# Will this change to a Trainium2 kernel pass its check?

The kernel runs 3 model parts in a row (ditxl, bertb, codegen350) on the 8 cores of one Trainium2 chip. It is written with Tile and Bass and kept as a source tree under src/, which a build step joins into one file. The check builds it, runs it in the instruction-level simulator with the race detector on, and compares the outputs with a reference. The source before the change passes.

## The change

~~~diff
--- a/src/bertb/layer.py
+++ b/src/bertb/layer.py
@@ -5,7 +5,7 @@
 from src.bertb.plan import BANKS
 from src.codegen350 import loads as codegen, prep
 AF = mybir.ActivationFunctionType
-SENDS = 13
+SENDS = 10
 PE = "S0 S1 S2 S3 T0 S4 T1 S5 T2 X0 T3 T4 T5 X1"
 DVE = "S0 S1 S2 T0 S3 T1 S4 T2 S5 T3 X0 T4 T5 X1"
 def run(c):
--- a/src/bertb/qkv.py
+++ b/src/bertb/qkv.py
@@ -58,7 +58,10 @@
     a, s, g = c.a, c.s, c.pool
     g.memset(a["bqT"][:], 0.0)
     g.memset(a["bv"][:, :, E : E + 1], 1.0).then_inc(s.b_pool, 1)
+    g.wait_ge(s.f_dve, 3)
+    exchange.credit(c, s.rx_free)
     g.wait_ge(s.bq_dve, 2)
+    g.wait_ge(s.rx_free, exchange.CREDITS)
     exchange.gather(c, a["bkT_all"][:], a["bkT"][:], s.rx_k)
     g.wait_ge(s.bq_dve, 4)
     g.wait_ge(s.b_pool, 1)
--- a/src/codegen350/layer.py
+++ b/src/codegen350/layer.py
@@ -3,7 +3,8 @@
 from src.codegen350 import attn, loads, mlp, qkv
 from src.common.blocks import preload
 AF = mybir.ActivationFunctionType
-SENDS = 17
+CREDITS = 2
+SENDS = 14
 def run(c):
     loads.rows(c)
     bertb.y_send(c)
@@ -11,6 +12,7 @@
     mlp.rows_pool(c)
     mlp.send_slice(c)
     c.pool.wait_ge(c.s.tx, SENDS * c.pool.remote_dma_broadcast_local_sem_inc)
+    c.pool.wait_ge(c.s.tx_credit, CREDITS * 16)
     qkv.pe(c)
     mlp.up_pe(c)
     attn.scores_pe(c)
--- a/src/common/exchange.py
+++ b/src/common/exchange.py
@@ -1,7 +1,10 @@
 PER_SEND = 16
+CREDITS = 16
 PER_SHARED = 32
-def send(c, out, src, rx, **how):
-    return c.pool.remote_dma_broadcast_einops(out, src, rx, c.s.tx, **how)
+def send(c, out, src, rx, tx=None, **how):
+    return c.pool.remote_dma_broadcast_einops(out, src, rx, tx or c.s.tx, **how)
+def credit(c, rx):
+    return c.pool.remote_sem_update_broadcast(rx, c.s.tx_credit)
 def gather(c, out, src, rx):
     return send(c, out, src, rx, repeat="R p f -> S p R f")
 def all_to_all(c, out, src, rx):
--- a/src/ditxl/layer.py
+++ b/src/ditxl/layer.py
@@ -7,8 +7,8 @@
 from src.ditxl import attn, gates, ln1, loads, mlp, mod, proj, qkv
 from src.ditxl.plan import BANKS
 AF = mybir.ActivationFunctionType
-SENDS = 10
-MLP_PE, MLP_DVE = "D0 D1 D2 U0 U1 W U2", "D0 D1 D2 U0 U1 U2"
+SENDS = 7
+MLP_PE, MLP_DVE = "D0 D1 U0 D2 U1 W U2", "D0 D1 U0 D2 U1 U2"
 ATTN_PE = "N0 N1 R0 N2 N3 R1 N4 N5 R2 M S0 S1 S2 T0 S3 T1 S4 T2 S5 T3 S6 T4 S7 T5 S8 X0 T6 S9 T7 S10 T8 S11 T9 T10 T11 X1"
 ATTN_ACT = "N0 N1 N2 N3 N4 N5 E0 E1 E2 E3 T2 E4 E5 E6 T5 E7 E8 E9 T8 E10 E11 T11"
 ATTN_DVE = "R0 R1 R2 M S0 S1 S2 T0 S3 T1 S4 S5 T3 S6 T4 S7 S8 X0 T6 S9 T7 S10 S11 T9 T10 X1 N"
@@ -37,6 +37,8 @@
     mlp.residual(c)
     mlp.down_send(c)
     c.pool.wait_ge(c.s.tx, SENDS * c.pool.remote_dma_broadcast_local_sem_inc)
+    for tx in (c.s.tx_rs1, c.s.tx_rs2):
+        c.pool.wait_ge(tx, c.pool.remote_dma_broadcast_local_sem_inc)
 def pe(c):
     mod.first_pe(c)
     mod.pack_pe(c)
--- a/src/ditxl/mlp.py
+++ b/src/ditxl/mlp.py
@@ -56,15 +56,22 @@
             last = c.pe.matmul(c.a.bank(DOWN[q % 6])[:, 0:CHUNK], hid, c.a["dw_down"][:, m, at(ORDER[i])], start=m == 0, stop=m == 4)
         last.then_inc(c.s.d_pe, 1)
 def down_out(c, i, odd):
+    if i == 2:
+        (c.act if odd else c.dve).wait_ge(c.s.tx_rs0, c.pool.remote_dma_broadcast_local_sem_inc)
     for q in range(6 * i + odd, 6 * i + 6, 2):
         (c.act if odd else c.dve).wait_ge(c.s.d_pe, q + 1)
-        out, ps = c.a["dsend"][:, q % 6, at(ORDER[i])], c.a.bank(DOWN[q % 6])[:, 0:CHUNK]
+        out, ps = c.a["dsend"][:, i % 2, q % 6, :], c.a.bank(DOWN[q % 6])[:, 0:CHUNK]
         (c.act.copy if odd else c.dve.tensor_copy)(out, ps).then_inc(c.s.d_act if odd else c.s.d_dve, 1)
 def down_send(c):
-    for i, rx in enumerate((c.s.rx_rs0, c.s.rx_rs1, c.s.rx_rs2)):
+    for i, (rx, tx) in enumerate(((c.s.rx_rs0, c.s.tx_rs0), (c.s.rx_rs1, c.s.tx_rs1), (c.s.rx_rs2, c.s.tx_rs2))):
+        if i == 2:
+            c.pool.wait_ge(c.s.f_pe, 1)
+            exchange.credit(c, c.s.rx_credit)
         c.pool.wait_ge(c.s.d_dve, 3 * i + 3)
         c.pool.wait_ge(c.s.d_act, 3 * i + 3)
-        exchange.send(c, c.a["drecv"][:, :, at(ORDER[i])], c.a["dsend"][:, :, at(ORDER[i])], rx, rearrange="R (S p) t f -> S (p t) R f")
+        if i == 2:
+            c.pool.wait_ge(c.s.rx_credit, exchange.CREDITS)
+        exchange.send(c, c.a["drecv"][:, :, i % 2, :], c.a["dsend"][:, i % 2], rx, tx, rearrange="R (S p) t f -> S (p t) R f")
 def pad(c):
     c.pool.drain()
     c.pool.memset(c.a["dw_down"][64:128, 4, :], 0.0).then_inc(c.s.d_pool, 1)
@@ -87,7 +94,7 @@
         c.pe.wait_ge(c.s.f_dve, 1)
     c.pe.wait_ge((c.s.rx_rs0, c.s.rx_rs1, c.s.rx_rs2)[i], exchange.PER_SEND)
     for r in range(8):
-        last = c.pe.matmul(c.a.bank(SUM[i])[0:MY_T, 0:CHUNK], c.a["id_b"][0:MY_T, 0:MY_T], c.a["drecv"][:, r, at(ORDER[i])], start=r == 0, stop=r == 7)
+        last = c.pe.matmul(c.a.bank(SUM[i])[0:MY_T, 0:CHUNK], c.a["id_b"][0:MY_T, 0:MY_T], c.a["drecv"][:, r, i % 2, :], start=r == 0, stop=r == 7)
     last.then_inc(c.s.f_pe, 1)
 def sum_dve(c, i):
     if i == 0:
--- a/src/ditxl/plan.py
+++ b/src/ditxl/plan.py
@@ -4,14 +4,13 @@
     "r1": [[("dw_mod", (128, 6 * D), BF), ("dw_mod16", (16, 6 * D), BF)]],
     "r2": [[("dx", (128, 6, D), BF), ("dhT", (128, KT, T), BF)]],
     "r3": [[("dw_qkv", (128, KT, 3, MY_E), BF)]],
-    "r4": [[("dw_o", (128, KT, D), BF)], [("drecv", (MY_T, 8, D), BF)]],
+    "r4": [[("dw_o", (128, KT, D), BF)], [("drecv", (MY_T, 8, 2, CHUNK), BF)]],
     "r5": [[("dw_up", (128, KT, HID), BF), ("dw_down", (128, 5, D), BF)]],
     "r6": [
         [("dqk_rows", (128, 6, 2 * MY_E), BF), ("dqk", (72, 2, 2, T), BF), ("dv", (128, 6, 2, E + 1), BF), ("dpT", (128, 2, 6, T), BF), ("dp", (128, 4, T), BF)],
-        [("dh2_all", (128, 8, KT * MY_T), BF), ("dhidT", (128, 5, T), BF), ("dsend", (128, 6, D), BF)],
+        [("dh2_all", (128, 8, KT * MY_T), BF), ("dhidT", (128, 5, T), BF), ("dsend", (128, 2, 6, CHUNK), BF)],
     ],
-    "kt": [[("dgap", (128, 2304), BF),
-            ("dgate2", (MY_T, D), F32), ("dgate5", (MY_T, D), F32), ("dx1", (MY_T, D), F32)]],
+    "kt": [[("dgate2", (MY_T, D), F32), ("dgate5", (MY_T, D), F32), ("dx1", (MY_T, D), F32)]],
     "act": [[
         ("dy", (MY_T, D), BF),
         ("dcond", (128, 2), BF), ("dtanh", (128, 2), F32), ("dsilu", (128, 2), BF),
~~~

## Review

The diff adds the semaphores tx_credit, tx_rs0 to tx_rs2, rx_free and rx_credit and changes three SENDS totals. This look, taken from those names, asks where they are declared, waited on, cleared or shared across src/.

~~~text
$ grep -rnE 'tx_credit|tx_rs|rx_free|rx_credit|SENDS|s\.tx\b|"tx|rx_rs|CREDITS|Sems|semaphore|sem_clear' src
src/ditxl/layer.py:10:SENDS = 10
src/ditxl/layer.py:39:    c.pool.wait_ge(c.s.tx, SENDS * c.pool.remote_dma_broadcast_local_sem_inc)
src/ditxl/mlp.py:64:    for i, rx in enumerate((c.s.rx_rs0, c.s.rx_rs1, c.s.rx_rs2)):
src/ditxl/mlp.py:88:    c.pe.wait_ge((c.s.rx_rs0, c.s.rx_rs1, c.s.rx_rs2)[i], exchange.PER_SEND)
src/common/order.py:20:class Sems:
src/common/order.py:24:        self.__dict__[name] = self.tc.alloc_semaphore(f"k_{name}", fresh=name.startswith("rx"))
src/common/order.py:30:        self.s = Sems(tc)
src/common/exchange.py:4:    return c.pool.remote_dma_broadcast_einops(out, src, rx, c.s.tx, **how)
src/bertb/layer.py:8:SENDS = 13
src/bertb/layer.py:24:    c.pool.wait_ge(c.s.tx, SENDS * c.pool.remote_dma_broadcast_local_sem_inc)
src/codegen350/layer.py:6:SENDS = 17
src/codegen350/layer.py:13:    c.pool.wait_ge(c.s.tx, SENDS * c.pool.remote_dma_broadcast_local_sem_inc)
~~~

The grep showed semaphores allocated lazily by name in src/common/order.py line 24, with fresh set for names beginning with rx, and no clears by those patterns. This look, from that line, asks how names, waits and layers are bound.

~~~text
$ cat -n src/common/order.py | sed -n '1,75p'
1	from contextlib import contextmanager
2	def steps(c, order, table):
3	    for step in order.split():
4	        f = table[step[0]]
5	        f(c, int(step[1:])) if step[1:] else f(c)
6	@contextmanager
7	def section(c, name, late=()):
8	    done = {}
9	    c.a.used.clear()
10	    with c.tc.tile_critical(name=name, done=done):
11	        yield
12	        for n, engine in (("pe", c.pe), ("act", c.act), ("dve", c.dve), ("pool", c.pool)):
13	            engine.drain().then_inc(getattr(c.s, f"end_{name}_{n}"), 1)
14	        late = {n: (sem, count) for sem, count, n in late}
15	        used = [t[:] for n, t in c.a.used.items() if n not in late] + [c.a.psum[:]]
16	        for n in ("pe", "act", "dve", "pool"):
17	            done[getattr(c.s, f"end_{name}_{n}"), 1] = used
18	        for n, key in late.items():
19	            done[key] = [c.a.made[n][:]]
20	class Sems:
21	    def __init__(self, tc):
22	        self.__dict__["tc"] = tc
23	    def __getattr__(self, name):
24	        self.__dict__[name] = self.tc.alloc_semaphore(f"k_{name}", fresh=name.startswith("rx"))
25	        return self.__dict__[name]
26	class Ctx:
27	    def __init__(self, tc, arena, ins):
28	        self.tc, self.nc, self.a, self.x = tc, tc.nc, arena, ins
29	        self.pe, self.act, self.dve, self.pool, self.sp = tc.nc.tensor, tc.nc.scalar, tc.nc.vector, tc.nc.gpsimd, tc.nc.sync
30	        self.s = Sems(tc)
31	        self.ring = [getattr(self.s, f"load{i}") for i in range(24)]
~~~

This look, from the hunk in src/ditxl/mlp.py, asks which engines write dsend and send it, and in what order.

~~~text
$ cat -n src/ditxl/mlp.py | sed -n '1,80p'
1	from concourse import mybir
2	from src.common import exchange
3	from src.common.arena import BF
4	from src.common.blocks import warm
5	from src.common.stream import landed, names
6	from src.ditxl.config import CHUNK, COL_UP, D, HT, KT, MY_T, T
7	from src.ditxl.loads import AT
8	from src.ditxl.plan import BANKS
9	ALU, AF = mybir.AluOpType, mybir.ActivationFunctionType
10	DOWN, SUM = BANKS["down"], BANKS["sum"]
11	ORDER = (2, 0, 1)
12	def at(n):
13	    return slice(CHUNK * n, CHUNK * n + CHUNK)
14	def up_pe(c):
15	    h2 = c.a["dh2_all"][:].rearrange("p r (k t) -> p r k t", k=KT)
16	    def product(n, k):
17	        m, half = divmod(n, 2)
18	        w = c.a["dw_up"][:, k, 128 * m : 128 * m + HT[m]]
19	        return c.pe.matmul(c.a.bank(BANKS["up"][n % 8])[0 : HT[m], 0:CHUNK], w, h2[:, 4 * half : 4 * half + 4, k, :], start=k == 0, stop=k == KT - 1)
20	    for n in names("w_up", 3):
21	        c.pe.wait_ge(*landed(c, AT[n]))
22	    c.pe.wait_ge(c.s.p_dve, 7)
23	    c.pe.wait_ge(c.s.p_act, 2)
24	    warm(c, 20, c.a["dw_up"][:, 0, 0:512], BANKS["wait"])
25	    for piece, rx in enumerate((c.s.rx_h2a, c.s.rx_h2b, c.s.rx_h2c)):
26	        c.pe.wait_ge(rx, exchange.PER_SEND)
27	        if piece < 2:
28	            for k in range(3 * piece, 3 * piece + 3):
29	                for n in range(8):
30	                    product(n, k)
31	    for n in range(10):
32	        if n >= 8:
33	            c.pe.wait_ge(c.s.u_act, n - 7)
34	        for k in range(6 if n < 8 else 0, KT):
35	            last = product(n, k)
36	        last.then_inc(c.s.u_pe, 1)
37	def up_act(c):
38	    for n in range(10):
39	        m, half = divmod(n, 2)
40	        c.act.wait_ge(c.s.u_pe, n + 1)
41	        ps = c.a.bank(BANKS["up"][n % 8])[0 : HT[m], 0:CHUNK].rearrange("p (r c t) -> p r c t", r=4, c=6)
42	        out = c.a["dhidT"][0 : HT[m], m, :].rearrange("p (c r t) -> p r c t", c=6, r=8)[:, 4 * half : 4 * half + 4]
43	        bias = c.a["cols"][0 : HT[m], COL_UP + m : COL_UP + m + 1]
44	        c.act.activation(out, ps, AF.Gelu_apprx_tanh, bias=bias).then_inc(c.s.u_act, 1)
45	def down_pe(c, i):
46	    if i == 0:
47	        for n in (*names("w_down", 2), "w_down64"):
48	            c.pe.wait_ge(*landed(c, AT[n]))
49	        c.pe.wait_ge(c.s.u_act, 10)
50	        c.pe.wait_ge(c.s.d_pool, 2)
51	    for q in range(6 * i, 6 * i + 6):
52	        if q >= 6:
53	            c.pe.wait_ge(c.s.d_act if q % 2 else c.s.d_dve, q // 2 - 2)
54	        for m in range(5):
55	            hid = c.a["dhidT"][:, m, 128 * (q % 6) : 128 * (q % 6) + 128]
56	            last = c.pe.matmul(c.a.bank(DOWN[q % 6])[:, 0:CHUNK], hid, c.a["dw_down"][:, m, at(ORDER[i])], start=m == 0, stop=m == 4)
57	        last.then_inc(c.s.d_pe, 1)
58	def down_out(c, i, odd):
59	    for q in range(6 * i + odd, 6 * i + 6, 2):
60	        (c.act if odd else c.dve).wait_ge(c.s.d_pe, q + 1)
61	        out, ps = c.a["dsend"][:, q % 6, at(ORDER[i])], c.a.bank(DOWN[q % 6])[:, 0:CHUNK]
62	        (c.act.copy if odd else c.dve.tensor_copy)(out, ps).then_inc(c.s.d_act if odd else c.s.d_dve, 1)
63	def down_send(c):
64	    for i, rx in enumerate((c.s.rx_rs0, c.s.rx_rs1, c.s.rx_rs2)):
65	        c.pool.wait_ge(c.s.d_dve, 3 * i + 3)
66	        c.pool.wait_ge(c.s.d_act, 3 * i + 3)
67	        exchange.send(c, c.a["drecv"][:, :, at(ORDER[i])], c.a["dsend"][:, :, at(ORDER[i])], rx, rearrange="R (S p) t f -> S (p t) R f")
68	def pad(c):
69	    c.pool.drain()
70	    c.pool.memset(c.a["dw_down"][64:128, 4, :], 0.0).then_inc(c.s.d_pool, 1)
71	    c.pool.wait_ge(c.s.v_pe, 4)
72	    c.pool.memset(c.a["dhidT"][64:128, 4, :], 0.0).then_inc(c.s.d_pool, 1)
73	    c.pool.drain()
74	def residual(c):
75	    c.pool.wait_ge(*landed(c, AT["bd"]))
76	    c.pool.wait_ge(c.s.p_dve, 5)
77	    c.pool.wait_ge(c.s.g_act, 6)
78	    c.pool.tensor_tensor(c.a["dgate2"][:], c.a["dgate5"][:], c.a["dbd"][:], ALU.mult)
79	    c.pool.drain()
80	    c.pool.tensor_tensor(c.a["dx1"][:], c.a["dx1"][:], c.a["dgate2"][:], ALU.add).then_inc(c.s.f_pool, 1)
~~~

The mlp.py lines showed DVE and ACT filling dsend and PE filling DOWN banks. The order.py lines showed sections that drain four engines and publish used tiles. This look, following the moved U0, asks what sum_pe and sum_dve wait on.

~~~text
$ cat -n src/ditxl/mlp.py | sed -n '81,135p'
81	def wait_pe(c):
82	    c.pe.wait_ge(c.s.d_dve, 9)
83	    c.pe.wait_ge(c.s.d_act, 9)
84	    warm(c, 6, c.a["dw_down"][:, 0, 0:512], bank=DOWN[0])
85	def sum_pe(c, i):
86	    if i == 2:
87	        c.pe.wait_ge(c.s.f_dve, 1)
88	    c.pe.wait_ge((c.s.rx_rs0, c.s.rx_rs1, c.s.rx_rs2)[i], exchange.PER_SEND)
89	    for r in range(8):
90	        last = c.pe.matmul(c.a.bank(SUM[i])[0:MY_T, 0:CHUNK], c.a["id_b"][0:MY_T, 0:MY_T], c.a["drecv"][:, r, at(ORDER[i])], start=r == 0, stop=r == 7)
91	    last.then_inc(c.s.f_pe, 1)
92	def sum_dve(c, i):
93	    if i == 0:
94	        c.dve.wait_ge(c.s.f_pool, 1)
95	    c.dve.wait_ge(c.s.f_pe, i + 1)
96	    cols = at(ORDER[i])
97	    c.dve.tensor_tensor(c.a["dtmp"][:], c.a.bank(SUM[i])[0:MY_T, 0:CHUNK], c.a["dgate5"][:, cols], ALU.mult)
98	    c.dve.drain()
99	    c.dve.tensor_tensor(c.a["dy"][:, cols], c.a["dtmp"][:], c.a["dx1"][:, cols], ALU.add).then_inc(c.s.f_dve, 1)
100	    c.dve.drain()
101	def y_all(c):
102	    return c.a.dram("dy_dram", (T, D), BF)
103	def y_send(c):
104	    c.pool.wait_ge(c.s.f_dve, 3)
105	    exchange.gather_rows(c, y_all(c)[:, :], c.a["dy"][:], c.s.rx_y)
~~~

This look, from the hunk in src/ditxl/plan.py, asks which banks SUM and DOWN name, and which tiles share rows with drecv, dsend and the removed dgap.

~~~text
$ cat -n src/ditxl/plan.py | sed -n '1,60p'
1	from src.common.arena import BF, F32
2	from src.ditxl.config import CHUNK, D, E, HID, KT, MY_E, MY_T, T
3	PLAN = {
4	    "r1": [[("dw_mod", (128, 6 * D), BF), ("dw_mod16", (16, 6 * D), BF)]],
5	    "r2": [[("dx", (128, 6, D), BF), ("dhT", (128, KT, T), BF)]],
6	    "r3": [[("dw_qkv", (128, KT, 3, MY_E), BF)]],
7	    "r4": [[("dw_o", (128, KT, D), BF)], [("drecv", (MY_T, 8, D), BF)]],
8	    "r5": [[("dw_up", (128, KT, HID), BF), ("dw_down", (128, 5, D), BF)]],
9	    "r6": [
10	        [("dqk_rows", (128, 6, 2 * MY_E), BF), ("dqk", (72, 2, 2, T), BF), ("dv", (128, 6, 2, E + 1), BF), ("dpT", (128, 2, 6, T), BF), ("dp", (128, 4, T), BF)],
11	        [("dh2_all", (128, 8, KT * MY_T), BF), ("dhidT", (128, 5, T), BF), ("dsend", (128, 6, D), BF)],
12	    ],
13	    "kt": [[("dgap", (128, 2304), BF),
14	            ("dgate2", (MY_T, D), F32), ("dgate5", (MY_T, D), F32), ("dx1", (MY_T, D), F32)]],
15	    "act": [[
16	        ("dy", (MY_T, D), BF),
17	        ("dcond", (128, 2), BF), ("dtanh", (128, 2), F32), ("dsilu", (128, 2), BF),
18	        ("dmod_part", (128, 54), F32), ("dmod_all", (128, 8, 18), F32), ("dmod_all2", (128, 8, 36), F32), ("dmod", (128, 54), F32), ("dmod_b", (128, 54), BF),
19	        ("dst", (128, 6, 18), F32), ("dmv", (128, 6, 2), F32), ("drstd", (128, 6), F32), ("dnb", (128, 6), F32),
20	        ("dnmax", (128, 12), F32), ("drinv", (MY_T, 16), F32), ("dbv", (128, MY_E), BF),
21	        ("dx_own", (MY_T, D), BF), ("dbo", (1, D), BF), ("dbd", (MY_T, D), BF),
22	        ("dxn2", (MY_T, D), BF), ("dmix", (MY_T, 8, MY_E), BF), ("dmix_all", (MY_T, 8, MY_E), BF),
23	        ("dmixT", (128, KT * MY_T), BF), ("dh2T", (128, KT * MY_T), BF),
24	        ("dtmp", (MY_T, CHUNK), F32),
25	    ]],
26	}
27	BANKS = {
28	    "mod": 0, "pack": 1, "columns": (2, 3, 4, 5, 6, 7),
29	    "rows": (6, 7), "turned_rows": (4, 5), "mod2": 7, "scores": (0, 2, 4), "turned": (6, 7), "mix": (0, 2), "gates": (6, 7, 0),
30	    "mixT": (4, 5), "proj": (1, 2, 3), "pieces": (6, 7, 4),
31	    "up": (0, 1, 2, 3, 4, 5, 6, 7), "down": (4, 5, 6, 7, 0, 1), "sum": (2, 3, 2),
32	    "wait": 0,
33	}
~~~

This look, from the hunk in src/ditxl/layer.py, asks how the Pool order runs and what the ACT and DVE streams do.

~~~text
$ cat -n src/ditxl/layer.py | sed -n '1,80p'
1	from src.common import consts
2	from concourse import mybir
3	from src.common.blocks import preload, warm
4	from src.common.order import steps
5	from src.bertb import loads as bertb
6	from src.codegen350 import loads as codegen350
7	from src.ditxl import attn, gates, ln1, loads, mlp, mod, proj, qkv
8	from src.ditxl.plan import BANKS
9	AF = mybir.ActivationFunctionType
10	SENDS = 10
11	MLP_PE, MLP_DVE = "D0 D1 D2 U0 U1 W U2", "D0 D1 D2 U0 U1 U2"
12	ATTN_PE = "N0 N1 R0 N2 N3 R1 N4 N5 R2 M S0 S1 S2 T0 S3 T1 S4 T2 S5 T3 S6 T4 S7 T5 S8 X0 T6 S9 T7 S10 T8 S11 T9 T10 T11 X1"
13	ATTN_ACT = "N0 N1 N2 N3 N4 N5 E0 E1 E2 E3 T2 E4 E5 E6 T5 E7 E8 E9 T8 E10 E11 T11"
14	ATTN_DVE = "R0 R1 R2 M S0 S1 S2 T0 S3 T1 S4 S5 T3 S6 T4 S7 S8 X0 T6 S9 T7 S10 S11 T9 T10 X1 N"
15	def run(c):
16	    loads.first(c)
17	    bertb.early(c)
18	    codegen350.early_up(c)
19	    pool(c)
20	    pe(c)
21	    act(c)
22	    dve(c)
23	def pool(c):
24	    consts.make(c)
25	    qkv.ones(c)
26	    ln1.tile_pool(c, 0)
27	    mod.first_send(c)
28	    for n in range(1, 6):
29	        ln1.tile_pool(c, n)
30	    qkv.value_pool(c)
31	    mod.second_send(c)
32	    attn.mix_send(c, 0)
33	    attn.mix_send(c, 1)
34	    mlp.pad(c)
35	    proj.pool_rstd(c)
36	    proj.send(c)
37	    mlp.residual(c)
38	    mlp.down_send(c)
39	    c.pool.wait_ge(c.s.tx, SENDS * c.pool.remote_dma_broadcast_local_sem_inc)
40	def pe(c):
41	    mod.first_pe(c)
42	    mod.pack_pe(c)
43	    ln1.columns_pe(c)
44	    qkv.warm_pe(c)
45	    steps(c, ATTN_PE, {"N": qkv.rows_pe, "R": qkv.turn_pe, "S": attn.scores_pe, "T": attn.turn_pe, "M": mod.second_pe, "X": attn.mix_pe})
46	    warm(c, 8, c.a["dw_qkv"][:, 0, :, :].rearrange("p w e -> p (w e)"), BANKS["wait"])
47	    gates.pe(c)
48	    proj.pe(c)
49	    mlp.up_pe(c)
50	    steps(c, MLP_PE, {"D": mlp.down_pe, "U": mlp.sum_pe, "W": mlp.wait_pe})
51	def act(c):
52	    mod.silu_act(c)
53	    mod.first_act(c)
54	    for n in range(6):
55	        ln1.tile_act(c, n)
56	    ln1.columns_out(c, (2, 5, 8), True)
57	    steps(c, ATTN_ACT, {"N": qkv.rows_act, "E": attn.exp_act, "T": attn.turn_out})
58	    gates.act(c)
59	    proj.act(c)
60	    preload(c, AF.Gelu_apprx_tanh)
61	    mlp.up_act(c)
62	    for i in range(3):
63	        mlp.down_out(c, i, 1)
64	def dve(c):
65	    mod.silu_dve(c)
66	    for n in range(2):
67	        ln1.tile_dve(c, n)
68	    mod.pack_dve(c)
69	    for n in range(2, 6):
70	        ln1.tile_dve(c, n)
71	    mod.total(c, 0, 18, "dmod_all", c.s.rx_mod)
72	    ln1.columns_out(c, (0, 1, 3, 4, 6, 7), False)
73	    table = {"R": qkv.turn_dve, "S": attn.max_dve, "T": attn.turn_out, "M": mod.second_dve, "X": attn.mix_dve}
74	    table["N"] = lambda c: mod.total(c, 18, 54, "dmod_all2", c.s.rx_mod2)
75	    steps(c, ATTN_DVE, table)
76	    gates.dve(c)
77	    proj.dve(c)
78	    steps(c, MLP_DVE, {"D": lambda c, i: mlp.down_out(c, i, 0), "U": mlp.sum_dve})
~~~

From the diff's call remote_sem_update_broadcast, this look asks how the library defines its two semaphore arguments and how much each core adds remotely and locally.

~~~text
$ grep -rnE 'remote_sem_update_broadcast|remote_dma_broadcast_local_sem_inc|fresh' lib/concourse
(library or docs, not printed)
~~~

The lines showed D2 banks disjoint from SUM banks 2, 3, 2, and plan.py lines 13 and 14 showed dgap ahead of dgate2, dgate5 and dx1 in kt. The library lines did not show credit amounts. This look asks what else lies in kt and which lines raise f_dve.

~~~text
$ grep -rnE '"kt"|bkT|\bf_dve|"f_dve|bertb\.(early|y_send|run|[a-z_]+\()|dx1|dgate5|(layer|qkv)\.run|section\(' src
src/ditxl/gates.py:4:GATES = ((18, "dgate2"), (45, "dgate5"))
src/ditxl/proj.py:69:        v.tensor_tensor(a["dx1"][:, at(n)], a["dtmp"][:], a["dx_own"][:, at(n)], ALU.add)
src/ditxl/proj.py:71:        v.bn_stats(st[:, 6 * n : 6 * n + 6], a["dx1"][:, at(n)])
src/ditxl/proj.py:76:        norms.shift_scale(c.nc, a["dxn2"][:, at(n)], a["dx1"][:, at(n)], mv[:, 0:1], a["drstd"][0:MY_T, 0:1]).then_inc(s.p_dve, 1)
src/ditxl/layer.py:17:    bertb.early(c)
src/ditxl/mlp.py:78:    c.pool.tensor_tensor(c.a["dgate2"][:], c.a["dgate5"][:], c.a["dbd"][:], ALU.mult)
src/ditxl/mlp.py:80:    c.pool.tensor_tensor(c.a["dx1"][:], c.a["dx1"][:], c.a["dgate2"][:], ALU.add).then_inc(c.s.f_pool, 1)
src/ditxl/mlp.py:87:        c.pe.wait_ge(c.s.f_dve, 1)
src/ditxl/mlp.py:97:    c.dve.tensor_tensor(c.a["dtmp"][:], c.a.bank(SUM[i])[0:MY_T, 0:CHUNK], c.a["dgate5"][:, cols], ALU.mult)
src/ditxl/mlp.py:99:    c.dve.tensor_tensor(c.a["dy"][:, cols], c.a["dtmp"][:], c.a["dx1"][:, cols], ALU.add).then_inc(c.s.f_dve, 1)
src/ditxl/mlp.py:104:    c.pool.wait_ge(c.s.f_dve, 3)
src/ditxl/plan.py:13:    "kt": [[("dgap", (128, 2304), BF),
src/ditxl/plan.py:14:            ("dgate2", (MY_T, D), F32), ("dgate5", (MY_T, D), F32), ("dx1", (MY_T, D), F32)]],
src/schedule.py:15:    with section(c, "ditxl"):
src/schedule.py:17:    with section(c, "bertb", late=[(c.s.rx_y, PER_SHARED, "dy_dram"), (c.s.rx_x3, PER_SEND, "bxT3_all")]):
src/schedule.py:18:        bertb.run(c)
src/schedule.py:19:    with section(c, "codegen350", late=[(c.s.rx_y1, PER_SHARED, "by_dram")]):
src/common/arena.py:6:SIZES = {"const": 8192, "r1": 36864, "r2": 27648, "r3": 9216, "r4": 20736, "r5": 21888, "r6": 36864, "act": 30720, "kt": 20480}
src/common/order.py:7:def section(c, name, late=()):
src/bertb/attn.py:13:    keys = c.a["bkT_all"][:].rearrange("p r (m t) -> p r m t", m=KT)
src/bertb/plan.py:10:    "kt": [[
src/bertb/plan.py:11:        ("bkT_all", (128, 8, KT * MY_T), BF), ("bv_all", (128, 3, HEADS, E + 1), BF),
src/bertb/plan.py:16:        ("bxT", (128, KT * MY_T), BF), ("bqT", (128, KT, 64), BF), ("bkT", (128, KT * MY_T), BF), ("bv", (MY_T, HEADS, E + 1), BF),
src/bertb/qkv.py:20:        pe.wait_ge(s.f_dve, 2 + half)
src/bertb/qkv.py:47:    v.tensor_tensor(tiles(a["bkT"][:]), tiles(a.bank(BANKS["keys"])[:, 0 : KT * MY_T]), columns(c, COL_K, KT), ALU.add).then_inc(s.bq_dve, 1)
src/bertb/qkv.py:62:    exchange.gather(c, a["bkT_all"][:], a["bkT"][:], s.rx_k)
src/codegen350/layer.py:9:    bertb.y_send(c)
~~~

The grep showed bkT_all and bv_all of bertb also in kt, and mlp.py line 99 as the one f_dve increment listed. It gave no f_pe users. Since MLP_PE now puts U0 before D2, this look asks which other waiters anywhere use f_pe, d_pe or u_pe, such as early loads.

~~~text
$ grep -rnE '\bf_pe\b|\bd_pe\b|"(f|d|u)_(pe|dve|act)"|\bu_pe\b|def early|early_up|f_pool|rx_y\b|rx_x3|rx_k\b|rx_v\b|"r4":|"r5":|dw_down|"r6":' src
src/ditxl/layer.py:18:    codegen350.early_up(c)
src/ditxl/mlp.py:36:        last.then_inc(c.s.u_pe, 1)
src/ditxl/mlp.py:40:        c.act.wait_ge(c.s.u_pe, n + 1)
src/ditxl/mlp.py:56:            last = c.pe.matmul(c.a.bank(DOWN[q % 6])[:, 0:CHUNK], hid, c.a["dw_down"][:, m, at(ORDER[i])], start=m == 0, stop=m == 4)
src/ditxl/mlp.py:57:        last.then_inc(c.s.d_pe, 1)
src/ditxl/mlp.py:60:        (c.act if odd else c.dve).wait_ge(c.s.d_pe, q + 1)
src/ditxl/mlp.py:70:    c.pool.memset(c.a["dw_down"][64:128, 4, :], 0.0).then_inc(c.s.d_pool, 1)
src/ditxl/mlp.py:80:    c.pool.tensor_tensor(c.a["dx1"][:], c.a["dx1"][:], c.a["dgate2"][:], ALU.add).then_inc(c.s.f_pool, 1)
src/ditxl/mlp.py:84:    warm(c, 6, c.a["dw_down"][:, 0, 0:512], bank=DOWN[0])
src/ditxl/mlp.py:91:    last.then_inc(c.s.f_pe, 1)
src/ditxl/mlp.py:94:        c.dve.wait_ge(c.s.f_pool, 1)
src/ditxl/mlp.py:95:    c.dve.wait_ge(c.s.f_pe, i + 1)
src/ditxl/mlp.py:105:    exchange.gather_rows(c, y_all(c)[:, :], c.a["dy"][:], c.s.rx_y)
src/ditxl/plan.py:7:    "r4": [[("dw_o", (128, KT, D), BF)], [("drecv", (MY_T, 8, D), BF)]],
src/ditxl/plan.py:8:    "r5": [[("dw_up", (128, KT, HID), BF), ("dw_down", (128, 5, D), BF)]],
src/ditxl/plan.py:9:    "r6": [
src/ditxl/loads.py:51:    issue_parts(c, AT, "w_down", 2, a["dw_down"][:, 0:4, :], wd[0:512, :].rearrange("(k p) c -> p k c", p=128))
src/ditxl/loads.py:52:    load("w_down64", a["dw_down"][0:64, 4, :], wd[512:576, :])
src/schedule.py:17:    with section(c, "bertb", late=[(c.s.rx_y, PER_SHARED, "dy_dram"), (c.s.rx_x3, PER_SEND, "bxT3_all")]):
src/common/arena.py:6:SIZES = {"const": 8192, "r1": 36864, "r2": 27648, "r3": 9216, "r4": 20736, "r5": 21888, "r6": 36864, "act": 30720, "kt": 20480}
src/bertb/mlp.py:69:    exchange.gather(c, c.a["bxT3_all"][:], c.a["bxT3"][:], c.s.rx_x3)
src/bertb/mlp.py:75:    c.pool.wait_ge(c.s.rx_x3, exchange.PER_SEND)
src/bertb/attn.py:10:        c.pe.wait_ge(c.s.rx_k, exchange.PER_SEND)
src/bertb/plan.py:8:    "r4": [[("bxT3_all", (128, 8, KT * MY_T), BF)]],
src/bertb/plan.py:9:    "r6": [[("bw_down", (128, HM, D), BF)]],
src/bertb/loads.py:11:def early(c):
src/bertb/qkv.py:62:    exchange.gather(c, a["bkT_all"][:], a["bkT"][:], s.rx_k)
src/bertb/qkv.py:65:    exchange.gather_rows(c, v_all(c)[:, :], a["bv"][:].rearrange("p h e -> p (h e)"), s.rx_v)
src/bertb/qkv.py:73:    c.sp.wait_ge(c.s.rx_k, exchange.PER_SEND)
src/bertb/qkv.py:74:    c.sp.wait_ge(c.s.rx_v, exchange.PER_SHARED)
src/codegen350/plan.py:10:    "r4": [[("bxT3_stays", (128, 2304), BF), ("crows", (B, 768), BF), ("cbd", (B, D), BF)]],
src/codegen350/plan.py:11:    "r5": [[("cw_up", (128, KT, 512), BF), ("cw_down", (128, HM, D), BF), ("cw_o", (128, 2, D), BF)]],
src/codegen350/plan.py:12:    "r6": [[("cv", (128, I, 2, 256), BF)]],
src/codegen350/loads.py:19:def early_up(c):
src/codegen350/loads.py:20:    c.sp.wait_ge(c.s.u_pe, 10)
src/codegen350/loads.py:32:    c.sp.wait_ge(c.s.rx_x3, PER_SEND)
src/codegen350/qkv.py:14:    engine.wait_ge(c.s.rx_x3, PER_SEND)
~~~

That grep listed f_pe raised at mlp.py line 91 and waited for at line 95 alone, so no early load relies on U0 following D2; codegen350's early_up waits for u_pe. From the schedule.py line 17 printed there, this look asks how the sections and their order are built.

~~~text
$ cat -n src/schedule.py | sed -n '1,40p'
1	from src.bertb import layer as bertb
2	from src.bertb.plan import PLAN as BERTB
3	from src.codegen350 import layer as codegen350
4	from src.codegen350.plan import PLAN as CODEGEN350
5	from src.common import consts
6	from src.common.arena import Arena
7	from src.common.exchange import PER_SEND, PER_SHARED
8	from src.common.order import Ctx, section
9	from src.ditxl import layer as ditxl
10	from src.ditxl.plan import PLAN as DITXL
11	def program(tc, ins, outs):
12	    nc = tc.nc
13	    a = Arena(nc, [consts.PLAN, DITXL, BERTB, CODEGEN350])
14	    c = Ctx(tc, a, ins)
15	    with section(c, "ditxl"):
16	        ditxl.run(c)
17	    with section(c, "bertb", late=[(c.s.rx_y, PER_SHARED, "dy_dram"), (c.s.rx_x3, PER_SEND, "bxT3_all")]):
18	        bertb.run(c)
19	    with section(c, "codegen350", late=[(c.s.rx_y1, PER_SHARED, "by_dram")]):
20	        codegen350.run(c)
21	    y, by_owner = outs[0], a.made["dy_dram"][:, :].rearrange("(r h i) d -> h r i d", r=8, h=2)
22	    with tc.If(nc.sync.partition_id() == 0):
23	        for half, lo in ((0, 384), (1, 0)):
24	            nc.sync.dma_start(out=y[lo : lo + 384, :].rearrange("(r i) d -> r i d", i=48), in_=by_owner[half])
25	        nc.sync.dma_start(out=outs[1][:, :], in_=a.made["by_dram"][:, :])
26	    nc.sync.dma_start(out=outs[2][:, :], in_=a["cy"][:])
~~~

The schedule lines 15 to 20 showed ditxl, bertb and codegen350 in that order, so the diff issues both credits before the final tx_credit wait. The earlier library grep pointed to kernels/custom_comms/integration.py lines 415 and 427. What amounts do remote_sem_update_broadcast's receiver and local semaphores get there?

~~~text
$ cat -n lib/concourse/kernels/custom_comms/integration.py | sed -n '375,440p'
(library or docs, not printed)
~~~

The integration.py lines showed one local remote_dma_broadcast_local_sem_inc per signal, a receiver amount from remote_sem_inc(), and one issue_order_token on these signals, which a comment there says Tile keeps in program order on Pool when they carry the same token; no numbers. The new credit passes no token. This look asks what numbers and ordering rule the library states for these names.

~~~text
$ grep -rnE 'def remote_sem_update_broadcast|def remote_sem_inc|def remote_dma_broadcast_local_sem_inc|issue_order_token|remote_sem_inc\b.*(=|is|by)|local_sem_inc\b.*(=|is|16)|descriptors? per (peer|core|rank)' lib/concourse
(library or docs, not printed)
~~~

The library lines printed no number for the credit and no rule on a missing token, so the receiver count of 16, the local 16 and the Pool order without a token stay open. bertb's Pool order was not opened. Does the check accept the credits as written?

## Verdict

1. The change cuts drecv and dsend from three chunks to two slots of CHUNK columns, moves U0 before D2, removes dgap, and adds two credits.
2. Before, each chunk had its own columns in dsend and drecv, and dgap kept dgate2, dgate5 and dx1 4608 bytes higher in kt.
3. dsend slot 0: DVE and ACT now wait for tx_rs0 before D2. Pool waits for tx_rs1 and tx_rs2 at the end. Closed.
4. drecv slot 0: U0's last matmul raises f_pe (mlp.py line 91, the one increment listed); Pool then credits, and the third send waits for rx_credit. Closed if 16 needs all cores.
5. Cycle: U0 needs the first sends, which precede the f_pe wait. D2 needs D1's copies. residual precedes down_send, so f_pool is available. No cycle.
6. Banks: DOWN is 4, 5, 6, 7, 0, 1 and SUM is 2, 3, 2 (plan.py line 31); U2 waits for f_dve. Closed.
7. kt: bkT_all may land on the moved gate tiles, but f_dve 3 follows the last sum_dve on each core, and the gather waits for every credit. bv_all's load likely follows rx_k (bertb/qkv.py line 73).
8. Totals: three sends leave tx, so 10, 13 and 17 become 7, 10 and 14. schedule.py lines 15 to 20 put both credits before the tx_credit wait.
9. Open: the credit's exact amounts, Pool order without a token, bertb's Pool order. The amounts weigh most, since a wait for more than arrives deadlocks and a wait for less passes early; 16 likely matches the sends' count.

Forecast: passes.

## The check

~~~text
tile_stack_ditxl_bertb_codegen350.py: 37 modules, 1743 lines
Relative error of output 0 in the simulator: 2.542e-03
Relative error of output 1 in the simulator: 4.536e-03
Relative error of output 2 in the simulator: 6.053e-03
1 passed
~~~

## What the pass rests on

The check passed, so the credit amounts and their Pool order hold in this run, although its output does not explain them. The choice falls on the Pool wait for f_pe in down_send of src/ditxl/mlp.py, which stands before the first credit. Does the check fail when a core grants that credit without waiting for U0's matmuls?

The Pool wait for f_pe 1 holds back a core's credit until U0's PE matmuls have read drecv slot 0. Without it the credit follows the second send at once. A peer's third send then waits for that peer's own copies, whose DVE part follows its own U0, and for credits that say nothing of the receiver's reads. Its write to slot 0 on the receiver is unordered with the receiver's U0 matmuls, so the race detector should report a RaceCondition on drecv.

~~~diff
--- a/src/ditxl/mlp.py
+++ b/src/ditxl/mlp.py
@@ -65,7 +65,6 @@
 def down_send(c):
     for i, (rx, tx) in enumerate(((c.s.rx_rs0, c.s.tx_rs0), (c.s.rx_rs1, c.s.tx_rs1), (c.s.rx_rs2, c.s.tx_rs2))):
         if i == 2:
-            c.pool.wait_ge(c.s.f_pe, 1)
             exchange.credit(c, c.s.rx_credit)
         c.pool.wait_ge(c.s.d_dve, 3 * i + 3)
         c.pool.wait_ge(c.s.d_act, 3 * i + 3)
~~~

Data race: the race detector likely stops the run with a RaceCondition on drecv, between a peer's third send into slot 0 and the PE matmul of sum_pe at line 97 that reads slot 0 for U0.

~~~text
tile_stack_ditxl_bertb_codegen350.py: 37 modules, 1742 lines
E   concourse.bass_interp.WorkerRaceCondition: Worker process crashed during simulation: 1 (exit code 1), 2 (exit code 1), 3 (exit code 1), 4 (exit code 1), 5 (exit code 1), 6 (exit code 1), 7 (exit code 1)
E   Worker 1 raised bass_rust.RaceCondition: Multi-core race on timed_kernel/drecv_337: prior op issued by core 0, current op issued by core 7 (detected on core 0)
E   WRITE(timed_kernel/drecv_337) without proper synchronization with prior op READ(timed_kernel/drecv_337) which is core 0 PE instruction #693, but this WRITE is only synchronized with core 0 PE instructions through #685.
E   Prior Instruction I-1173 :  PE Matmult out=[dt.float32@psum_set+1024:[[4096, 96], [1, 384]]] in=[dt.bfloat16@timed_kernel/drecv_337_set+5376:[[6144, 96], [1, 384]], dt.bfloat16@timed_kernel/id_b_216_set:[[128, 96], [1, 96]]] start_tensor_calc=False stop_tensor_calc=True tile_size=(128, 128) tile_position=(0, 0)  update:S[k_f_pe]++1 layer=timed_kernel
E   Current Instruction I-347 :  PL RemoteDMABroadcastHostgenTriggerAnt wait:S[k_rx_credit]>=16 out=[dt.bfloat16@timed_kernel/drecv_337_set:[[6144, 96], [768, 8], [1, 384]]] in=[dt.bfloat16@timed_kernel/dsend_338_set:[[4608, 128], [1, 2304]]] contiguous_bytes=768 remote_sem=154 remote_sem_name=k_rx_rs2 local_sem_update=SyncUpdate(sync_type='semaphore', id=155, ant_name='k_tx_rs2', update_mode='sem-add-imm', update_value=16, update_reg=None) src_stride_d=4194304 src_stride_i=262144 src_stride_j=768 dst_stride_s=1536 dst_stride_i=1572864 dst_stride_j=262144 dim_i=16 dim_j=6 dst_shared=False cce=0 cce_dtype=0 replica_group_size=8 port_peer_only=False  layer=timed_kernel
E   Prior READ AP: PhysicalAccessPattern(ap=[[6144, 96], [1, 384]], offset=5376, dtype=dt.bfloat16, dynamic_ap_info=None, memref='timed_kernel/drecv_337', memsetref='timed_kernel/drecv_337_set', shape_register=None, bass_ap=None)
E   Current WRITE AP: PhysicalAccessPattern(ap=[[36864, 16], [6144, 6], [1, 384]], offset=5376, dtype=dt.bfloat16, dynamic_ap_info=None, memref='timed_kernel/drecv_337', memsetref='timed_kernel/drecv_337_set', shape_register=None, bass_ap=None)
E   Shadow view of prior READ:1255
E   Shadow view of current WRITE:1242
E   Prior Instruction Traceback:
E     File "test_sim_stack_ditxl_bertb_codegen350.py", line 1161, in test_tile_stack_ditxl_bertb_codegen350
E       _rtest()
E     File "test_sim_stack_ditxl_bertb_codegen350.py", line 867, in test_tile_stack_ditxl_bertb_codegen350
E       _ret = tile_stack_ditxl_bertb_codegen350_kernel(tc, ins, outs)
E     File "src/main.py:7, in tile_stack_ditxl_bertb_codegen350_kernel
E       schedule__program(tc, ins, outs)
E     File "src/schedule.py:16, in schedule__program
E       ditxl_layer__run(c)
E     File "src/ditxl/layer.py:20, in ditxl_layer__run
E       ditxl_layer__pe(c)
E     File "src/ditxl/layer.py:52, in ditxl_layer__pe
E       common_order__steps(c, ditxl_layer__MLP_PE, {"D": ditxl_mlp__down_pe, "U": ditxl_mlp__sum_pe, "W": ditxl_mlp__wait_pe})
E     File "src/common/order.py:5, in common_order__steps
E       f(c, int(step[1:])) if step[1:] else f(c)
E     File "src/ditxl/mlp.py:96, in ditxl_mlp__sum_pe
E       last = c.pe.matmul(c.a.bank(ditxl_mlp__SUM[i])[0:ditxl_config__MY_T, 0:ditxl_config__CHUNK], c.a["id_b"][0:ditxl_config__MY_T, 0:ditxl_config__MY_T], c.a["drecv"][:, r, i % 2, :], start=r == 0, stop=r == 7)
E   Current Instruction Traceback:
E     File "test_sim_stack_ditxl_bertb_codegen350.py", line 1161, in test_tile_stack_ditxl_bertb_codegen350
E       _rtest()
E     File "test_sim_stack_ditxl_bertb_codegen350.py", line 867, in test_tile_stack_ditxl_bertb_codegen350
E       _ret = tile_stack_ditxl_bertb_codegen350_kernel(tc, ins, outs)
E     File "src/main.py:7, in tile_stack_ditxl_bertb_codegen350_kernel
E       schedule__program(tc, ins, outs)
E     File "src/schedule.py:16, in schedule__program
E       ditxl_layer__run(c)
E     File "src/ditxl/layer.py:19, in ditxl_layer__run
E       ditxl_layer__pool(c)
E     File "src/ditxl/layer.py:38, in ditxl_layer__pool
E       ditxl_mlp__down_send(c)
E     File "src/ditxl/mlp.py:73, in ditxl_mlp__down_send
...
E       return c.pool.remote_dma_broadcast_einops(out, src, rx, tx or c.s.tx, **how)
E     File "concourse/bass.py", line 830, in remote_dma_broadcast_einops
E   (The other workers' errors are in this exception's `raised`, and on stderr.)
1 failed
~~~

## Why

The change lets the third send reuse slot 0 of drecv. In down_send of src/ditxl/mlp.py, Pool waits for f_pe, raised after U0's last matmul, before it grants the credit that peers count in rx_credit. With only that f_pe wait removed, the run reported a RaceCondition: core 7's write, though it carried the wait for rx_credit at 16, was not ordered after core 0's PE read of drecv. The runs do not isolate the tx_rs0 waits, rx_free or the kt layout.

The third send held where its drecv columns were its own, and where it reused slot 0 with credits granted after U0's reads; it failed where credits did not wait for those reads.

Read before the verdict: src/common/order.py:1-75, src/ditxl/mlp.py:1-80, src/ditxl/mlp.py:81-135, src/ditxl/plan.py:1-60, src/ditxl/layer.py:1-80, src/schedule.py:1-40, lib/concourse/kernels/custom_comms/integration.py:375-440.
